# Will this change to a Trainium2 kernel pass its check?

The kernel runs 3 model parts in a row (bitnet, griffin, tinyllama) on the 8 cores of one Trainium2 chip. It is written with Tile and Bass and kept as a source tree under src/, which a build step joins into one file. The check builds it, runs it in the instruction-level simulator with the race detector on, and compares the outputs with a reference. The source before the change passes.

## The change

~~~diff
--- a/src/bitnet/load.py
+++ b/src/bitnet/load.py
@@ -1,5 +1,5 @@
 from concourse import bass
-from src.bitnet.config import CHUNKS, FF_BLOCKS, FF_OWN, FF_TAIL, HALF_T, T, TAIL_AT, UP_AT
+from src.bitnet.config import CHUNKS, FF_BLOCKS, FF_OWN, FF_TAIL, HALF_T, KV_OWN, T, TAIL_AT, UP_AT
 from src.common.dims import CORES, P, blocks
 def chunks(w, cols):
     return w[:, cols].rearrange("(k p) n -> p k n", p=P)
@@ -8,8 +8,9 @@
 def extra(core):
     return bass.ds(core.quad * P + 2048, P)
 def inputs(k):
-    x, g = k.ins["bitnet_x"], k.ar.sb("b_ga")
-    k.stream.load(g, [(g[:], k.ins["bitnet_g_a"].rearrange("(p k) -> p k", p=P))], "small")
+    x = k.ins["bitnet_x"]
+    k.cols.add("b_ga", k.ins["bitnet_g_a"].rearrange("(k p) -> k p", p=P))
+    k.cols.load("rows0", k.nc.scalar)
     for b, (a, m) in enumerate(blocks(T)):
         t = k.ar.sb(("b_x0", "b_x1", "b_x2r")[b])
         k.stream.load(t, [(t[:], x[a : a + m, :])])
@@ -31,11 +32,11 @@
     k.cols.add("b_gm", gm[bass.ds(k.core.quad + 16, 1), :])
 def kv(k):
     t = k.ar.sb("b_wkv")
-    k.stream.load(t, [(t[:, s], k.ins[f"bitnet_w_{n}"].rearrange("(p k) n -> p (k n)", p=P)) for s, n in enumerate("kv")])
+    k.stream.load(t, [(t[:, :, s], chunks(k.ins[f"bitnet_w_{n}"], slice(0, KV_OWN))) for s, n in enumerate("kv")])
 def queries(k):
     w = k.ins["bitnet_w_q"]
     for name, cols in (("b_wq", own(k.core)), ("b_wqx", extra(k.core))):
-        k.stream.load(k.ar.sb(name), [(k.ar.sb(name)[:], w[:, cols].rearrange("(p k) n -> p k n", p=P))])
+        k.stream.load(k.ar.sb(name), [(k.ar.sb(name)[:], chunks(w, cols))])
 def out(k):
     for name, cols in (("b_wo", own(k.core)), ("b_wox", extra(k.core))):
         k.stream.load(k.ar.sb(name), [(k.ar.sb(name)[:], chunks(k.ins["bitnet_w_o"], cols))])
@@ -56,13 +57,14 @@
     t, u = k.ar.sb(name), k.ar.sb(last)
     k.stream.load(t, [(t[:, r], body[:, r, :, cols]) for r in range(CORES)], after=after)
     k.stream.load(u, [(u[:], tail[:, :, cols])], after=after)
-def down(k, after):
-    down_part(k, "b_wd", "b_wdt", own(k.core), after)
+def down(k):
+    down_part(k, "b_wd", "b_wdt", own(k.core), None)
+def down_extra(k, after):
     down_part(k, "b_wdx", "b_wdtx", extra(k.core), after)
 def clear(k):
     nc, ar = k.nc, k.ar
     nc.gpsimd.memset(ar.sb("b_rope")[64:, :, 2, :], 0.0)
-    nc.gpsimd.memset(ar.sb("b_kvrow")[64:, :, 2, :], 0.0)
+    nc.gpsimd.memset(ar.sb("b_kvrow")[64:, 2, :], 0.0)
     for i in range(2):
         for at in (FF_OWN, UP_AT - 16):
             nc.gpsimd.memset(ar.sb(f"b_wgu{i}")[:, :, at : at + 16], 0.0)
--- a/src/bitnet/norm_in.py
+++ b/src/bitnet/norm_in.py
@@ -10,20 +10,20 @@
     for c in range(CHUNKS):
         ps = ar.bank(c % 4, (P, T), k.f32)
         for b, (a, m) in enumerate(blocks(T)):
-            nc.tensor.matmul(ps[:, a : a + m], x_rows(k, b)[:, c::CHUNKS], ar.sb("ident")[:m, :m], start=True, stop=True)
+            nc.tensor.matmul(ps[:, a : a + m], x_rows(k, b)[:, c * P : c * P + P], ar.sb("ident")[:m, :m], start=True, stop=True)
         warm(nc, ar, 7, 1, 256)
-        gain = ar.sb("b_ga32")[:, c : c + 1]
+        gain = k.cols.col("b_ga", c)
         if c % 5 in (1, 3):
             nc.scalar.activation(ar.sb("b_xT")[:, c, :], ps[:], ACT.Copy, scale=gain)
         else:
             nc.vector.tensor_scalar(ar.sb("b_xT")[:, c, :], ps[:], gain, None, ALU.mult)
-def gains(k):
-    k.nc.vector.tensor_copy(k.ar.sb("b_ga32")[:], k.ar.sb("b_ga")[:])
 def stats(k):
     nc, ar = k.nc, k.ar
-    st = ar.sb("b_stat")
-    for b, (_, m) in enumerate(blocks(T)):
-        nc.scalar.activation(ar.sb("b_junk")[:m, :], x_rows(k, b)[:], ACT.Square, accum_out=st[:m, b : b + 1])
+    st, junk = ar.sb("b_stat"), ar.sb("b_junk")
+    for b in range(2):
+        nc.scalar.activation(junk[:, b, :], x_rows(k, b)[:], ACT.Square, accum_out=st[:, b : b + 1])
+    x = x_rows(k, 2)[:]
+    nc.vector.scalar_tensor_tensor(junk[:64, 2, :], x, 1.0, x, ALU.mult, ALU.mult, accum_out=st[:64, 2:3])
     rsqrt_mean(nc, ar, st[:, 3:6], st[:, 0:3], T, D, EPS)
 def rope_tables(k):
     nc, ar = k.nc, k.ar
--- a/src/bitnet/plan.py
+++ b/src/bitnet/plan.py
@@ -6,9 +6,11 @@
     Item("b_x0", (P, D), BF, LOAD, B_IN),
     Item("b_x1", (P, D), BF, LOAD, B_IN),
     Item("b_x2r", (64, D), BF, LOAD, B_IN),
-    Item("b_junk", (P, D), BF, LOAD, B_IN),
-    Item("b_ga", (P, CHUNKS), BF, LOAD, B_IN),
-    Item("b_ga32", (P, CHUNKS), F32, LOAD, B_IN),
+    Item("b_junk", (P, 3, D), BF, B_IN, B_IN),
+    Item("b_wkv", (P, CHUNKS, 2, KV_OWN), BF, LOAD, B_KV),
+    Item("b_kvrow", (P, 3, 2 * KV_OWN), BF, LOAD, B_Q),
+    Item("b_kall", (P, 3, 640), BF, B_Q, B_Q),
+    Item("b_vall", (P, 3, 640), BF, B_Q, B_Q),
     Item("b_xown", (P, 2, 256), BF, LOAD, B_Q),
     Item("b_xownb", (64, 256), BF, LOAD, B_Q),
     Item("b_xext", (80, 2, P), BF, LOAD, B_Q),
@@ -20,18 +22,16 @@
     Item("b_cosq", (P, T), F32, B_IN, B_ATTN),
     Item("b_sinq", (P, T), F32, B_IN, B_ATTN),
     Item("b_turn", (P, T), F32, B_Q, B_ATTN, 4),
-    Item("b_wkv", (P, 2, CHUNKS * KV_OWN), BF, LOAD, B_KV),
     Item("b_wq", (P, CHUNKS, 256), BF, LOAD, B_Q),
     Item("b_wqx", (P, CHUNKS, P), BF, LOAD, B_ATTN),
     Item("b_wo", (P, CHUNKS, 256), BF, LOAD, B_OUT),
     Item("b_wox", (P, CHUNKS, P), BF, LOAD, B_OUT),
     Item("b_wgu0", (P, 10, UP_AT + FF_BLOCKS * P), BF, LOAD, B_UP),
     Item("b_wgu1", (P, 10, UP_AT + FF_BLOCKS * P), BF, LOAD, B_UP),
-    Item("b_wd", (P, CORES, FF_BLOCKS, 256), BF, B_OUT, B_DOWN),
+    Item("b_wd", (P, CORES, FF_BLOCKS, 256), BF, B_Q, B_DOWN),
     Item("b_wdx", (P, CORES, FF_BLOCKS, P), BF, B_OUT, B_DOWN),
-    Item("b_wdt", (FF_TAIL, CORES, 256), BF, B_OUT, B_DOWN),
+    Item("b_wdt", (FF_TAIL, CORES, 256), BF, B_Q, B_DOWN),
     Item("b_wdtx", (FF_TAIL, CORES, P), BF, B_OUT, B_DOWN),
-    Item("b_kvrow", (P, 2, 3, KV_OWN), BF, LOAD, B_Q),
     Item("b_krow", (P, 3, 2, P), BF, B_Q, B_Q),
     Item("b_krot", (P, 3, 2, P), BF, B_Q, B_Q),
     Item("b_ktmp", (P, 4, 3, 2, 64), F32, B_Q, B_Q),
--- a/src/bitnet/qkv.py
+++ b/src/bitnet/qkv.py
@@ -7,20 +7,19 @@
     nc, ar = k.nc, k.ar
     w, own = ar.sb("b_wkv"), ar.sb("b_kvrow")
     for b, (a, m) in enumerate(blocks(T)):
-        ps = ar.bank((6, 7, 0)[b], (P, 2, KV_OWN), k.f32)
-        accumulate(nc, ps[:m], [(ar.sb("b_xT")[:, c, a : a + m], w[:, :, c * KV_OWN : (c + 1) * KV_OWN]) for c in range(CHUNKS)])
-        src = ps[:m].rearrange("p s n -> p s n")
-        nc.vector.tensor_scalar(own[:m, :, b, :], src, ar.sb("b_stat")[:m, 3 + b : 4 + b], None, ALU.mult)
-    for s in range(2):
-        k.ex.send(landing(k)[:, s], own[:, s], "R p b c -> S p b (R c)")
-def landing(k):
-    return k.ar.sb("ex_b")[:, : 2 * 3 * 640].rearrange("p (s b n) -> p s b n", s=2, b=3)
+        ps = ar.bank((6, 5, 0)[b], (P, 2 * KV_OWN), k.f32)
+        accumulate(nc, ps[:m], [(ar.sb("b_xT")[:, c, a : a + m], w[:, c].rearrange("p s n -> p (s n)")) for c in range(CHUNKS)])
+        nc.vector.tensor_scalar(own[:m, b, :], ps[:m], ar.sb("b_stat")[:m, 3 + b : 4 + b], None, ALU.mult)
+    k.marks["kv"] = k.ex.gather(k.ex.view("ex_b", 6 * KV_OWN), own[:].rearrange("p b n -> p (b n)"))
 def pick(k):
-    nc, ar, got = k.nc, k.ar, landing(k)
-    for s, (name, copy) in enumerate((("b_krow", nc.vector.tensor_copy), ("b_v", nc.gpsimd.tensor_copy))):
-        t = ar.sb(name)
-        copy(t[:, :, 0, :], got[:, s, :, bass.ds(k.core.pair * P, P)])
-        copy(t[:, :, 1, :], got[:, s, :, 512:640])
+    nc, ar = k.nc, k.ar
+    got = k.ex.view("ex_b", 6 * KV_OWN).rearrange("p r (b s n) -> p b r s n", b=3, s=2)
+    for s, (row, name, engine) in enumerate((("b_kall", "b_krow", nc.vector), ("b_vall", "b_v", nc.gpsimd))):
+        every, t = ar.sb(row), ar.sb(name)
+        for b in range(3):
+            engine.tensor_copy(every[:, b].rearrange("p (r n) -> p r n", r=8), got[:, b, :, s, :])
+        engine.tensor_copy(t[:, :, 0, :], every[:, :, bass.ds(k.core.pair * P, P)])
+        engine.tensor_copy(t[:, :, 1, :], every[:, :, 512:640])
 def turn_keys(k):
     nc, ar = k.nc, k.ar
     row, out, tmp = (ar.sb(n) for n in ("b_krow", "b_krot", "b_ktmp"))
--- a/src/common/consts.py
+++ b/src/common/consts.py
@@ -9,6 +9,7 @@
         Item("ones32", (P, P), F32, 0, last),
         Item("tri", (P, P), BF, 0, last),
         Item("expo", (P, 4), F32, 0, last),
+        Item("rows0", (P, P), BF, 0, 1),
         Item("rows", (P, P), BF, 0, 4),
         Item("cols", (P, P), F32, 0, last),
     ]
@@ -36,11 +37,11 @@
         self.pieces.append((self._take(name, rows.shape[0]), rows))
     def repeat(self, name, row, times):
         self.pieces.append((self._take(name, 1), row.unsqueeze(1).broadcast_to([1, times, row.shape[1]])))
-    def load(self, rows):
+    def load(self, rows, engine):
         t = self.ar.sb(rows)
         for at, src in self.pieces:
             dst = t[at, :] if len(src.shape) == 2 else t[at, :].rearrange("r (i n) -> r i n", i=src.shape[1])
-            self.nc.gpsimd.dma_start(out=dst, in_=src)
+            engine.dma_start(out=dst, in_=src)
         self.pieces = []
     def turn(self, rows, bank):
         a, n = self.first, self.n - self.first
--- a/src/schedule.py
+++ b/src/schedule.py
@@ -29,7 +29,7 @@
     load.gains(k)
     g_load.columns(k)
     t_load.columns(k)
-    k.cols.load("rows")
+    k.cols.load("rows", k.nc.gpsimd)
 def tables_of_all(k):
     rates.columns(k)
     proj.zero_pad(k)
@@ -38,10 +38,11 @@
     tables.zero_queries(k)
 def bitnet(k):
     start(k)
-    norm_in.gains(k)
+    k.cols.turn("rows0", 7)
     norm_in.turn_x(k)
     norm_in.stats(k)
     qkv.kv(k)
+    load.down(k)
     later_columns(k)
     norm_in.rope_tables(k)
     weave = Weave()
@@ -55,7 +56,8 @@
     attend.run(k, weave)
     k.cols.turn("rows", 1)
     out.run(k)
-    load.down(k, k.marks["x2"])
+    consts.warm(k.nc, k.ar, 4, 6)
+    load.down_extra(k, k.marks["x2"])
     for t, name in (("g_wu", "w_u"), ("g_wy", "w_y"), ("g_wr", "w_r"), ("g_wi", "w_i")):
         g_load.weight(k, t, name)
     up.run(k)
@@ -67,9 +69,10 @@
     k.nc.scalar.preload_act_table(ACT.Gelu_apprx_tanh)
 def griffin(k):
     proj.run(k)
+    consts.warm(k.nc, k.ar, 4, 10)
     g_load.weight(k, "g_wd", "w_mdown", k.marks["u"])
     gates.run(k)
-    t_load.cache(k, "t_k", "tinyllama_k_past", k.marks["g"])
+    t_load.cache(k, "t_k", "tinyllama_k_past")
     down.rows(k)
     g_out.run(k)
     t_load.cache(k, "t_v", "tinyllama_v_past", k.marks["x2b"])
@@ -83,16 +86,16 @@
     cache.turn_keys(k, range(6, 12))
     g_down.rows(k)
     t_enter.mine(k)
+    down.send(k)
+    g_down.send(k)
     t_enter.rstd(k)
     t_qkv.queries(k)
     t_qkv.keys(k)
     t_qkv.values(k)
-    down.send(k)
-    g_down.send(k)
+    down.store(k)
+    g_down.store(k)
     t_attend.run(k)
     t_out.send_mix(k)
-    down.store(k)
-    g_down.store(k)
     t_out.project(k)
     t_out.finish(k)
 def run(k):
~~~

## Review

Which files make up src/, so that the code behind the memory plan and the exchange can be found?

~~~text
$ wc -l src/*
    1 src/NAME
   78 src/bitnet/attend.py
   20 src/bitnet/blocks.py
   15 src/bitnet/config.py
   47 src/bitnet/down.py
   68 src/bitnet/load.py
   54 src/bitnet/norm_in.py
   34 src/bitnet/out.py
   59 src/bitnet/plan.py
   60 src/bitnet/qkv.py
   45 src/bitnet/up.py
  206 src/build.py
   57 src/common/arena.py
   56 src/common/consts.py
   18 src/common/dims.py
   29 src/common/exchange.py
   19 src/common/kit.py
   31 src/common/matmul.py
   27 src/common/norms.py
    6 src/common/order.py
    2 src/common/stages.py
   17 src/common/stream.py
   16 src/common/weave.py
    8 src/griffin/config.py
   33 src/griffin/down.py
   19 src/griffin/enter.py
   33 src/griffin/gates.py
   12 src/griffin/load.py
   22 src/griffin/out.py
   31 src/griffin/plan.py
   53 src/griffin/proj.py
   13 src/griffin/rates.py
   28 src/griffin/up.py
   25 src/main.py
  102 src/schedule.py
   65 src/tinyllama/attend.py
   12 src/tinyllama/cache.py
   11 src/tinyllama/config.py
   25 src/tinyllama/enter.py
   23 src/tinyllama/load.py
   31 src/tinyllama/out.py
   39 src/tinyllama/plan.py
   38 src/tinyllama/qkv.py
   26 src/tinyllama/tables.py
 1614 total
~~~

The listing gave the file names, among them src/common/arena.py with 57 lines. How does the arena place items, and what happens when two items overlap or when the memory runs out?

~~~text
$ cat -n src/common/arena.py | sed -n '1,57p'
1	from dataclasses import dataclass
2	from src.common.dims import row_bytes
3	SBUF_BYTES = 190 * 1024
4	BANK_BYTES = 2048
5	BANKS = 8
6	ALIGN = 64
7	@dataclass(frozen=True)
8	class Item:
9	    name: str
10	    shape: tuple
11	    dtype: object
12	    first: int
13	    last: int
14	    copies: int = 1
15	    def one(self):
16	        return -(-row_bytes(self.shape, self.dtype) // ALIGN) * ALIGN
17	    def bytes(self):
18	        return self.one() * self.copies
19	def pack(items):
20	    placed, offsets = [], {}
21	    for it in sorted(items, key=lambda i: (-i.bytes(), i.first, i.name)):
22	        live = sorted((o, o + n) for o, n, a, b in placed if a <= it.last and it.first <= b)
23	        at = 0
24	        for lo, hi in live:
25	            if lo - at >= it.bytes():
26	                break
27	            at = max(at, hi)
28	        assert at + it.bytes() <= SBUF_BYTES, f"arena: no room for {it.name} at {at}, {it.bytes()} bytes"
29	        assert it.name not in offsets, f"arena: {it.name} is listed twice"
30	        offsets[it.name] = at
31	        placed.append((at, it.bytes(), it.first, it.last))
32	    return offsets
33	class Arena:
34	    def __init__(self, tc, stack, items):
35	        self.items = {it.name: it for it in items}
36	        self.offsets = pack(items)
37	        self.pool = stack.enter_context(tc.sbuf_pool(name="arena", bufs=1))
38	        self.banks = stack.enter_context(tc.psum_pool(name="banks", bufs=1))
39	        self.tiles, self.turn, self.made = {}, {}, 0
40	    def _tile(self, it, copy):
41	        self.made += 1
42	        tag = f"{it.name}_{self.made}"
43	        return self.pool.tile(list(it.shape), it.dtype, name=tag, tag=tag, offset=self.offsets[it.name] + copy * it.one())
44	    def sb(self, name):
45	        if name not in self.tiles:
46	            self.tiles[name] = self._tile(self.items[name], 0)
47	        return self.tiles[name]
48	    def next(self, name):
49	        it = self.items[name]
50	        n = self.turn.get(name, 0)
51	        self.turn[name] = n + 1
52	        return self._tile(it, n % it.copies)
53	    def bank(self, k, shape, dtype):
54	        assert k * BANK_BYTES + row_bytes(shape, dtype) <= BANKS * BANK_BYTES, shape
55	        self.made += 1
56	        tag = f"bank{k}_{self.made}"
57	        return self.banks.tile(list(shape), dtype, name=tag, tag=tag, offset=k * BANK_BYTES)
~~~

The listing names src/common/exchange.py with 29 lines. How do gather and send place data, and which semaphores or waits do they use?

~~~text
$ cat -n src/common/exchange.py | sed -n '1,29p'
1	from src.common.arena import Item
2	from src.common.dims import BF, CORES, F32, GROUPS, P
3	from src.common.order import wait_for
4	from src.common.stages import LAST, LOAD
5	SENDS = 40
6	BUFFERS = {"ex_a": (P, 9216, BF), "ex_b": (P, 9216, BF), "ex_t": (48, 2560, BF), "ex_p0": (CORES, 320, F32), "ex_p1": (CORES, 320, F32)}
7	ITEMS = [Item(n, (p, c), t, LOAD, LAST) for n, (p, c, t) in BUFFERS.items()]
8	class Exchange:
9	    def __init__(self, tc, stack, arena):
10	        self.tc, self.ar = tc, arena
11	        bufs = [arena.sb(n)[:] for n in BUFFERS]
12	        self.cc = stack.enter_context(tc.collective(replica_groups=GROUPS, shared_outs=bufs, sems=SENDS))
13	        self.free = list(self.cc.sems)
14	    def view(self, name, width, at=0, rows=None):
15	        buf = self.ar.sb(name)
16	        n = buf.shape[0] if rows is None else rows
17	        return buf[:n, at : at + CORES * width].rearrange("p (r f) -> p r f", r=CORES)
18	    def send(self, every, mine, pattern, after=None):
19	        sem = self.free.pop(0)
20	        inc = self.cc.remote_dma_broadcast_einops(every, mine, remote_sem=sem, repeat=pattern)
21	        if after is not None:
22	            wait_for(self.tc, self.cc.last_trigger, after, "the landing bytes are free")
23	        sent = self.cc.last_trigger
24	        self.cc.wait_inc(sem, inc, acquire=[every])
25	        return sent
26	    def gather(self, every, mine, after=None):
27	        return self.send(every, mine, "R p f -> S p R f", after)
28	    def stack(self, every, mine, after=None):
29	        return self.send(every, mine, "R p f -> S (R p) f", after)
~~~

The listing names src/bitnet/plan.py with 59 lines, whose items the change moves and resizes. Which items does it list, with which sizes and spans of stages?

~~~text
$ cat -n src/bitnet/plan.py | sed -n '1,59p'
1	from src.bitnet.config import CHUNKS, D, FF_BLOCKS, FF_TAIL, HALF_T, KV_OWN, OWN, T, UP_AT
2	from src.common.arena import Item
3	from src.common.dims import BF, CORES, F32, P
4	from src.common.stages import B_ATTN, B_DOWN, B_IN, B_KV, B_OUT, B_Q, B_UP, G_OUT, LOAD, T_OUT
5	ITEMS = [
6	    Item("b_x0", (P, D), BF, LOAD, B_IN),
7	    Item("b_x1", (P, D), BF, LOAD, B_IN),
8	    Item("b_x2r", (64, D), BF, LOAD, B_IN),
9	    Item("b_junk", (P, D), BF, LOAD, B_IN),
10	    Item("b_ga", (P, CHUNKS), BF, LOAD, B_IN),
11	    Item("b_ga32", (P, CHUNKS), F32, LOAD, B_IN),
12	    Item("b_xown", (P, 2, 256), BF, LOAD, B_Q),
13	    Item("b_xownb", (64, 256), BF, LOAD, B_Q),
14	    Item("b_xext", (80, 2, P), BF, LOAD, B_Q),
15	    Item("b_xT", (P, CHUNKS, T), BF, B_IN, B_ATTN),
16	    Item("b_xres", (P, OWN), F32, B_IN, B_OUT),
17	    Item("b_stat", (P, 16), F32, LOAD, B_DOWN),
18	    Item("b_rope", (P, 2, 3, 64), BF, LOAD, B_Q),
19	    Item("b_rstd", (P, T), F32, B_IN, B_Q),
20	    Item("b_cosq", (P, T), F32, B_IN, B_ATTN),
21	    Item("b_sinq", (P, T), F32, B_IN, B_ATTN),
22	    Item("b_turn", (P, T), F32, B_Q, B_ATTN, 4),
23	    Item("b_wkv", (P, 2, CHUNKS * KV_OWN), BF, LOAD, B_KV),
24	    Item("b_wq", (P, CHUNKS, 256), BF, LOAD, B_Q),
25	    Item("b_wqx", (P, CHUNKS, P), BF, LOAD, B_ATTN),
26	    Item("b_wo", (P, CHUNKS, 256), BF, LOAD, B_OUT),
27	    Item("b_wox", (P, CHUNKS, P), BF, LOAD, B_OUT),
28	    Item("b_wgu0", (P, 10, UP_AT + FF_BLOCKS * P), BF, LOAD, B_UP),
29	    Item("b_wgu1", (P, 10, UP_AT + FF_BLOCKS * P), BF, LOAD, B_UP),
30	    Item("b_wd", (P, CORES, FF_BLOCKS, 256), BF, B_OUT, B_DOWN),
31	    Item("b_wdx", (P, CORES, FF_BLOCKS, P), BF, B_OUT, B_DOWN),
32	    Item("b_wdt", (FF_TAIL, CORES, 256), BF, B_OUT, B_DOWN),
33	    Item("b_wdtx", (FF_TAIL, CORES, P), BF, B_OUT, B_DOWN),
34	    Item("b_kvrow", (P, 2, 3, KV_OWN), BF, LOAD, B_Q),
35	    Item("b_krow", (P, 3, 2, P), BF, B_Q, B_Q),
36	    Item("b_krot", (P, 3, 2, P), BF, B_Q, B_Q),
37	    Item("b_ktmp", (P, 4, 3, 2, 64), F32, B_Q, B_Q),
38	    Item("b_kT", (P, 2, T), BF, B_Q, B_ATTN),
39	    Item("b_v", (P, 3, 2, P), BF, B_Q, B_ATTN),
40	    Item("b_qT", (P, 3, T), BF, B_Q, B_ATTN),
41	    Item("b_qx", (P, HALF_T), BF, B_Q, B_ATTN),
42	    Item("b_masks", (80, 2, 2, T), BF, LOAD, B_IN),
43	    Item("b_maskx", (80, 2, T), BF, LOAD, B_ATTN),
44	    Item("b_p", (P, T), BF, B_ATTN, B_ATTN, 6),
45	    Item("b_pT", (P, 3, P), BF, B_ATTN, B_ATTN, 3),
46	    Item("b_soft", (P, 4), F32, B_ATTN, B_ATTN, 6),
47	    Item("b_mix", (P, OWN), BF, B_ATTN, B_OUT),
48	    Item("b_x2", (P, OWN), F32, B_OUT, B_DOWN),
49	    Item("b_x2g", (P, OWN), BF, B_OUT, B_UP),
50	    Item("b_sq", (P, OWN), BF, B_OUT, B_OUT),
51	    Item("b_part", (1, T), F32, B_OUT, B_UP),
52	    Item("b_rstd2", (P, T), F32, B_UP, B_UP),
53	    Item("b_act", (P, 3, T), F32, B_UP, B_UP, 2),
54	    Item("b_hid", (P, FF_BLOCKS, T), BF, B_UP, B_DOWN),
55	    Item("b_hidt", (FF_TAIL, T), BF, B_UP, B_DOWN),
56	    Item("b_y", (P, OWN), BF, B_DOWN, G_OUT),
57	    Item("b_yrow", (P, 3, 256), BF, B_DOWN, T_OUT),
58	    Item("b_yrowx", (80, 2, P), BF, B_DOWN, T_OUT),
59	]
~~~

In arena.py the offset of an item depends on the items placed before it, the larger ones first, and on their spans, so a resized or moved item can shift those placed after it; plan.py shows the spans. How does src/bitnet/norm_in.py use x, the gains, the banks and the junk tile?

~~~text
$ cat -n src/bitnet/norm_in.py | sed -n '1,54p'
1	from src.bitnet.config import CHUNKS, D, EPS, SCALE, T
2	from src.common.consts import warm
3	from src.common.dims import ACT, ALU, BF, P, blocks
4	from src.common.matmul import Turns
5	from src.common.norms import columns_to_rows, rsqrt_mean
6	def x_rows(k, b):
7	    return k.ar.sb(("b_x0", "b_x1", "b_x2r")[b])
8	def turn_x(k):
9	    nc, ar = k.nc, k.ar
10	    for c in range(CHUNKS):
11	        ps = ar.bank(c % 4, (P, T), k.f32)
12	        for b, (a, m) in enumerate(blocks(T)):
13	            nc.tensor.matmul(ps[:, a : a + m], x_rows(k, b)[:, c::CHUNKS], ar.sb("ident")[:m, :m], start=True, stop=True)
14	        warm(nc, ar, 7, 1, 256)
15	        gain = ar.sb("b_ga32")[:, c : c + 1]
16	        if c % 5 in (1, 3):
17	            nc.scalar.activation(ar.sb("b_xT")[:, c, :], ps[:], ACT.Copy, scale=gain)
18	        else:
19	            nc.vector.tensor_scalar(ar.sb("b_xT")[:, c, :], ps[:], gain, None, ALU.mult)
20	def gains(k):
21	    k.nc.vector.tensor_copy(k.ar.sb("b_ga32")[:], k.ar.sb("b_ga")[:])
22	def stats(k):
23	    nc, ar = k.nc, k.ar
24	    st = ar.sb("b_stat")
25	    for b, (_, m) in enumerate(blocks(T)):
26	        nc.scalar.activation(ar.sb("b_junk")[:m, :], x_rows(k, b)[:], ACT.Square, accum_out=st[:m, b : b + 1])
27	    rsqrt_mean(nc, ar, st[:, 3:6], st[:, 0:3], T, D, EPS)
28	def rope_tables(k):
29	    nc, ar = k.nc, k.ar
30	    rows = ar.bank(4, (P, T), k.f32)
31	    columns_to_rows(nc, ar, rows, ar.sb("b_stat")[:, 3:6], T)
32	    rstd = ar.sb("b_rstd")
33	    nc.vector.tensor_scalar(rstd[:], rows[:], SCALE, None, ALU.mult)
34	    for i, name in enumerate(("b_cosq", "b_sinq")):
35	        ps = ar.bank(5 + i, (P, T), BF)
36	        for h in range(2):
37	            for b, (a, m) in enumerate(blocks(T)):
38	                nc.tensor.transpose(ps[64 * h : 64 * h + 64, a : a + m], ar.sb("b_rope")[:m, i, b, :], ar.sb("ident")[:m, :m])
39	        nc.vector.tensor_tensor(ar.sb(name)[:], ps[:], rstd[:], ALU.mult)
40	    nc.vector.tensor_scalar(ar.sb("b_sinq")[64:], ar.sb("b_sinq")[64:], -1.0, None, ALU.mult)
41	def residual(k):
42	    nc, ar = k.nc, k.ar
43	    turns = Turns(nc, ar, (5, 6))
44	    out = ar.sb("b_xres")
45	    for j in range(2):
46	        ps = turns.bank((P, T))
47	        for b, (a, m) in enumerate(blocks(T)):
48	            rows = ar.sb("b_xown")[:, b, :] if b < 2 else ar.sb("b_xownb")[:]
49	            turns.turn(ps[:, a : a + m], rows[:, j * P : (j + 1) * P])
50	        turns.leave(out[:, j * T : (j + 1) * T], ps[:])
51	    ps = turns.bank((P, 160))
52	    for b in range(2):
53	        turns.turn(ps[:, 80 * b : 80 * b + 80], ar.sb("b_xext")[:, b, :])
54	    turns.leave(out[:, 2 * T :], ps[:])
~~~

In exchange.py send adds a wait for the landing bytes solely when after is given. How does src/bitnet/qkv.py use the landing bytes, the banks and the column order of q, k and v?

~~~text
$ cat -n src/bitnet/qkv.py | sed -n '1,60p'
1	from concourse import bass
2	from src.bitnet.blocks import mine
3	from src.bitnet.config import CHUNKS, KV_OWN, T
4	from src.common.dims import ALU, BF, P, blocks
5	from src.common.matmul import Sum, accumulate
6	def kv(k):
7	    nc, ar = k.nc, k.ar
8	    w, own = ar.sb("b_wkv"), ar.sb("b_kvrow")
9	    for b, (a, m) in enumerate(blocks(T)):
10	        ps = ar.bank((6, 7, 0)[b], (P, 2, KV_OWN), k.f32)
11	        accumulate(nc, ps[:m], [(ar.sb("b_xT")[:, c, a : a + m], w[:, :, c * KV_OWN : (c + 1) * KV_OWN]) for c in range(CHUNKS)])
12	        src = ps[:m].rearrange("p s n -> p s n")
13	        nc.vector.tensor_scalar(own[:m, :, b, :], src, ar.sb("b_stat")[:m, 3 + b : 4 + b], None, ALU.mult)
14	    for s in range(2):
15	        k.ex.send(landing(k)[:, s], own[:, s], "R p b c -> S p b (R c)")
16	def landing(k):
17	    return k.ar.sb("ex_b")[:, : 2 * 3 * 640].rearrange("p (s b n) -> p s b n", s=2, b=3)
18	def pick(k):
19	    nc, ar, got = k.nc, k.ar, landing(k)
20	    for s, (name, copy) in enumerate((("b_krow", nc.vector.tensor_copy), ("b_v", nc.gpsimd.tensor_copy))):
21	        t = ar.sb(name)
22	        copy(t[:, :, 0, :], got[:, s, :, bass.ds(k.core.pair * P, P)])
23	        copy(t[:, :, 1, :], got[:, s, :, 512:640])
24	def turn_keys(k):
25	    nc, ar = k.nc, k.ar
26	    row, out, tmp = (ar.sb(n) for n in ("b_krow", "b_krot", "b_ktmp"))
27	    lo, hi = row[:, :, :, :64], row[:, :, :, 64:]
28	    cos, sin = (ar.sb("b_rope")[:, i].unsqueeze(2).broadcast_to([P, 3, 2, 64]) for i in range(2))
29	    nc.vector.tensor_tensor(tmp[:, 0], hi, sin, ALU.mult)
30	    nc.vector.tensor_tensor(tmp[:, 1], lo, cos, ALU.mult)
31	    nc.vector.tensor_tensor(out[:, :, :, :64], tmp[:, 1], tmp[:, 0], ALU.subtract)
32	    nc.vector.tensor_tensor(tmp[:, 2], lo, sin, ALU.mult)
33	    nc.vector.tensor_tensor(tmp[:, 3], hi, cos, ALU.mult)
34	    nc.vector.tensor_tensor(out[:, :, :, 64:], tmp[:, 3], tmp[:, 2], ALU.add)
35	    for g in range(2):
36	        ps = ar.bank(2 + g, (P, T), BF)
37	        for b, (a, m) in enumerate(blocks(T)):
38	            nc.tensor.transpose(ps[:, a : a + m], out[:m, b, g, :], ar.sb("ident")[:m, :m])
39	        nc.scalar.copy(ar.sb("b_kT")[:, g, :], ps[:])
40	def rotate(k, out, ps, cos, sin):
41	    nc, ar = k.nc, k.ar
42	    a, b = ar.next("b_turn"), ar.next("b_turn")
43	    nc.vector.tensor_tensor(a[:], ps[:], cos[:], ALU.mult)
44	    nc.vector.tensor_tensor(b[:64], ps[64:], sin[64:], ALU.mult)
45	    nc.vector.tensor_tensor(b[64:], ps[:64], sin[:64], ALU.mult)
46	    nc.gpsimd.tensor_tensor(out, a[:], b[:], ALU.add)
47	def queries(k, j):
48	    ar = k.ar
49	    ps = ar.bank((6, 7, 5)[j], (P, T), k.f32)
50	    s = Sum(k.nc, ps[:], CHUNKS)
51	    w = ar.sb("b_wqx") if j == 2 else ar.sb("b_wq")[:, :, j * P : j * P + P]
52	    def piece(c):
53	        def go():
54	            s.add([(w[:, i, :], ar.sb("b_xT")[:, i, :]) for i in range(c, c + 4)])
55	            if c + 4 == CHUNKS:
56	                rotate(k, ar.sb("b_qT")[:, j, :], ps, ar.sb("b_cosq"), ar.sb("b_sinq"))
57	                if j == 2:
58	                    k.nc.vector.tensor_copy(ar.sb("b_qx")[:], mine(k, ar.sb("b_qT")[:, 2, :]))
59	        return go
60	    return [piece(c) for c in range(0, CHUNKS, 4)]
~~~

plan.py gives b_masks the last stage B_IN, while the change now loads b_wd from stage B_Q on. Where does src/bitnet/attend.py create and read b_masks and b_maskx, and which banks does it use?

~~~text
$ cat -n src/bitnet/attend.py | sed -n '1,78p'
1	from concourse import bass
2	from src.bitnet.blocks import PARTS
3	from src.bitnet.config import HALF_T, OWN, T
4	from src.common.consts import MASKED
5	from src.common.dims import ACT, ALU, AXIS_X, BF, P, blocks
6	from src.common.matmul import accumulate
7	from src.common.weave import in_steps
8	def masks(k):
9	    nc, ar = k.nc, k.ar
10	    both = ar.sb("b_masks")
11	    nc.gpsimd.memset(both[:], 0.0)
12	    for h in range(2):
13	        for b in range(2):
14	            one = both[:, h, b, :]
15	            nc.gpsimd.affine_select(one, one, [[-1, T]], ALU.is_ge, MASKED, base=HALF_T * h + 80 * b, channel_multiplier=1)
16	    nc.gpsimd.tensor_copy(ar.sb("b_maskx")[:], both[:, bass.ds(k.core.half, 1), :, :].squeeze(1))
17	class Unit:
18	    def __init__(self, k, n, q, kT, v, mask, out):
19	        self.k, self.n, self.q, self.kT, self.v, self.mask, self.out = k, n, q, kT, v, mask, out
20	        self.m, self.keys = q.shape[1], kT.shape[1]
21	    def score(self):
22	        k, m, keys = self.k, self.m, self.keys
23	        nc, ar = k.nc, k.ar
24	        at, rows = self.mask
25	        self.s = ar.bank(self.n % 2, (P, T), k.f32)
26	        nc.tensor.matmul(self.s[:m, :keys], self.q, self.kT, start=True, stop=False)
27	        nc.tensor.matmul(self.s[:m, at : at + rows.shape[1]], ar.sb("ident")[:m, :m], rows, start=False, stop=True)
28	    def soft(self):
29	        k, m, keys = self.k, self.m, self.keys
30	        nc, ar = k.nc, k.ar
31	        self.st, self.e = ar.next("b_soft"), ar.next("b_p")
32	        nc.vector.reduce_max(self.st[:m, 0:1], self.s[:m, :keys], AXIS_X, negate=True)
33	        bias, total = self.st[:m, 0:1], self.st[:m, 1:2]
34	        nc.scalar.activation(self.e[:m, :keys], self.s[:m, :keys], ACT.Exp, bias=bias, accum_out=total)
35	    def turn(self):
36	        k, m, keys = self.k, self.m, self.keys
37	        nc, ar = k.nc, k.ar
38	        p = ar.next("b_p")
39	        nc.vector.reciprocal(self.st[:m, 2:3], self.st[:m, 1:2])
40	        nc.vector.tensor_scalar(p[:m, :keys], self.e[:m, :keys], self.st[:m, 2:3], None, ALU.mult)
41	        self.pT, ps = ar.next("b_pT"), ar.bank(2 + self.n % 2, (P, 3, P), BF)
42	        parts = blocks(keys)
43	        for c, (a, w) in enumerate(parts):
44	            nc.tensor.transpose(ps[:w, c, :m], p[:m, a : a + w], ar.sb("ident")[:m, :m])
45	        full = sum(w == P for _, w in parts)
46	        copy = nc.vector.tensor_copy if self.n % 2 else nc.scalar.copy
47	        copy(self.pT[:, :full, :m], ps[:, :full, :m])
48	        if full < len(parts):
49	            w = parts[-1][1]
50	            copy(self.pT[:w, full, :m], ps[:w, full, :m])
51	    def mix(self):
52	        k, m = self.k, self.m
53	        mix = k.ar.bank(4, (P, P), k.f32)
54	        accumulate(k.nc, mix[:, :m], [(self.v[:w, c, :], self.pT[:w, c, :m]) for c, (_, w) in enumerate(blocks(self.keys))])
55	        k.nc.scalar.copy(self.out, mix[:, :m])
56	def units(k):
57	    ar, out = k.ar, []
58	    for j in range(2):
59	        for a, m in blocks(T):
60	            q, to = ar.sb("b_qT")[:, j, a : a + m], ar.sb("b_mix")[:, j * T + a : j * T + a + m]
61	            mask = (a, ar.sb("tri")[:m, :m])
62	            out.append(Unit(k, len(out), q, ar.sb("b_kT")[:, 0, : a + m], ar.sb("b_v")[:, :, 0, :], mask, to))
63	    for b in range(2):
64	        at = slice(80 * b, 80 * b + 80)
65	        q, to = ar.sb("b_qx")[:, at], ar.sb("b_mix")[:, PARTS[2]][:, at]
66	        out.append(Unit(k, len(out), q, ar.sb("b_kT")[:, 1, :], ar.sb("b_v")[:, :, 1, :], (0, ar.sb("b_maskx")[:, b, :]), to))
67	    return out
68	def run(k, weave):
69	    us = units(k)
70	    def mix(i):
71	        us[i].mix()
72	        if i in (2, 5, 7):
73	            j = (2, 5, 7).index(i)
74	            k.marks["mix"] = k.ex.gather(k.ex.view("ex_a", OWN)[:, :, PARTS[j]], k.ar.sb("b_mix")[:, PARTS[j]])
75	    def score(i):
76	        us[i].score()
77	        weave.fill()
78	    in_steps([score, lambda i: us[i].soft(), lambda i: us[i].turn(), mix], len(us))
~~~

The spans hold for masks, since b_masks is read at attend.py lines 15 and 16, both in masks. The change adds a warm in bank 4 after out.run and sends b_wd in before it. Which banks, tiles and marks does src/bitnet/out.py use?

~~~text
$ cat -n src/bitnet/out.py | sed -n '1,34p'
1	from src.bitnet.blocks import PARTS, mine, moving, parts, three_blocks
2	from src.bitnet.config import D, EPS, HALF_T, OWN, T
3	from src.common import norms
4	from src.common.dims import ACT, ALU, P
5	from src.common.matmul import Sum, accumulate
6	def run(k):
7	    nc, ar = k.nc, k.ar
8	    x2, x2g, sq, res = (parts(ar.sb(n)) for n in ("b_x2", "b_x2g", "b_sq", "b_xres"))
9	    acts = moving(k.ex.view("ex_a", OWN))
10	    landing = k.ex.view("ex_b", OWN)
11	    ps = [ar.bank((6, 7, 5)[j], (P, T), k.f32) for j in range(3)]
12	    def leave(j):
13	        got = ps[j][:] if j < 2 else mine(k, ps[j])
14	        nc.vector.tensor_tensor(x2[j], got, res[j], ALU.add)
15	        nc.vector.tensor_scalar(x2g[j], x2[j], k.cols.col("b_gm", j), None, ALU.mult)
16	        k.marks["x2"] = k.ex.gather(landing[:, :, PARTS[j]], x2g[j])
17	        nc.scalar.activation(sq[j], x2[j], ACT.Square)
18	    def pairs(j):
19	        w = ar.sb("b_wo")[:, :, j * P : j * P + P] if j < 2 else ar.sb("b_wox")
20	        return [[(w[:, c, :], a) for c, a in part] for part in acts]
21	    three_blocks([Sum(nc, p[:], 20) for p in ps], pairs, leave)
22	    part = ar.bank(4, (1, T + HALF_T), k.f32)
23	    one = ar.sb("ones")[:, :1]
24	    accumulate(nc, part[:, :T], [(one, sq[j]) for j in range(2)])
25	    accumulate(nc, part[:, T:], [(one, sq[2])])
26	    nc.vector.tensor_copy(ar.sb("b_part")[:], part[:, :T])
27	    half = mine(k, ar.sb("b_part"))
28	    nc.vector.tensor_tensor(half, half, part[:, T:], ALU.add)
29	    k.ex.stack(ar.sb("ex_p0")[:, :T], ar.sb("b_part")[:])
30	def rstd_sum(k):
31	    ar = k.ar
32	    norms.rstd_sum(k.nc, ar, ar.sb("ex_p0")[:, :T], ar.sb("b_stat")[:, 6:9], T, D, EPS, 4)
33	def rstd_spread(k):
34	    norms.rstd_spread(k.nc, k.ar, k.ar.sb("b_rstd2"), k.ar.sb("b_stat")[:, 6:9], T, 4)
~~~

Within run, out.py last uses bank 4 at line 28, before the added warm; rstd_sum and rstd_spread pass bank 4 on at lines 32 and 34. Which size constants does src/bitnet/config.py give?

~~~text
$ grep -rnE 'accum_out|scalar_tensor_tensor|cols\.add|cols\.repeat|OWN|^FF_|^T, |row_bytes|^UP_AT|^TAIL_AT|^HALF_T|^CHUNKS|b_xT' src/bitnet/config.py
1:T, D = 320, 2560
2:CHUNKS = D // 128
4:HALF_T = T // 2
7:OWN = 2 * T + HALF_T
8:KV_OWN = 80
10:FF_OWN = FF // 8
11:FF_BLOCKS = FF_OWN // 128
12:FF_TAIL = FF_OWN - 128 * FF_BLOCKS
14:TAIL_AT = 128 * FF_BLOCKS
15:UP_AT = TAIL_AT + 128
~~~

Offsets still need the sizes of every item. Which items does src/griffin/plan.py list?

~~~text
$ cat -n src/griffin/plan.py | sed -n '1,31p'
1	from src.common.arena import Item
2	from src.common.dims import BF, CORES, F32, P
3	from src.common.stages import B_DOWN, B_UP, G_DOWN, G_GATE, G_OUT, G_PROJ, G_UP, T_OUT
4	from src.griffin.config import CHUNKS, FF_BLOCKS, FF_OWN, OWN, T, TAPS
5	ITEMS = [
6	    Item("g_wu", (P, CHUNKS, 256), BF, B_UP, G_PROJ),
7	    Item("g_wy", (P, CHUNKS, 256), BF, B_UP, G_PROJ),
8	    Item("g_wr", (P, CHUNKS, 256), BF, B_UP, G_GATE),
9	    Item("g_wi", (P, CHUNKS, 256), BF, B_UP, G_GATE),
10	    Item("g_wo", (P, CHUNKS, 256), BF, B_UP, G_OUT),
11	    Item("g_wg", (P, CHUNKS, FF_OWN), BF, B_DOWN, G_UP),
12	    Item("g_wm", (P, CHUNKS, FF_OWN), BF, B_DOWN, G_UP),
13	    Item("g_wd", (P, CORES * FF_BLOCKS, 256), BF, B_DOWN, G_DOWN),
14	    Item("g_col", (P, 32), F32, B_DOWN, G_DOWN),
15	    Item("g_xg", (P, OWN), BF, B_DOWN, G_PROJ),
16	    Item("g_sq", (P, OWN), BF, B_DOWN, G_OUT),
17	    Item("g_part", (1, T), F32, B_DOWN, G_UP),
18	    Item("g_rstd", (P, T), F32, G_PROJ, G_UP),
19	    Item("g_pad", (P, 2, T + TAPS - 1), F32, B_DOWN, G_PROJ),
20	    Item("g_tmp", (P, T), F32, G_PROJ, G_UP, 6),
21	    Item("g_side", (P, 2, T), F32, G_PROJ, G_GATE),
22	    Item("g_u", (P, 2, T), F32, G_PROJ, G_GATE),
23	    Item("g_ub", (P, OWN), BF, G_PROJ, G_GATE),
24	    Item("g_gate", (P, 7, T), F32, G_GATE, G_GATE, 2),
25	    Item("g_mix", (P, OWN), BF, G_GATE, G_OUT),
26	    Item("g_x2", (P, OWN), F32, G_OUT, G_DOWN),
27	    Item("g_x2g", (P, OWN), BF, G_OUT, G_UP),
28	    Item("g_hid", (P, FF_BLOCKS, T), BF, G_UP, G_DOWN),
29	    Item("g_y", (P, OWN), BF, G_DOWN, T_OUT),
30	    Item("g_yrow", (P, 2, 256), BF, G_DOWN, T_OUT),
31	]
~~~

The new stats uses scalar_tensor_tensor with accum_out and two mult operations. Do other passing lines of src use scalar_tensor_tensor with accum_out and the same operations, and who reads b_xT and marks["kv"]?

~~~text
$ grep -rnE 'accum_out|scalar_tensor_tensor|"b_xT"|marks\["kv"\]' src
src/griffin/gates.py:26:    nc.vector.scalar_tensor_tensor(iu, ti, 1.0, ar.sb("g_u")[:, j, :], ALU.add, ALU.mult)
src/griffin/gates.py:30:    nc.vector.scalar_tensor_tensor(feed, iu, 0.5, left, ALU.mult, ALU.mult)
src/griffin/proj.py:46:        nc.vector.scalar_tensor_tensor(out, pad[:, i : i + T], k.cols.col("g_taps", 2 * i + j), out, ALU.mult, ALU.add)
src/griffin/rates.py:8:    nc.vector.scalar_tensor_tensor(size, rate, -1.0, rate, ALU.mult, ALU.max)
src/griffin/rates.py:11:    nc.vector.scalar_tensor_tensor(soft, rate, 0.0, soft, ALU.max, ALU.add)
src/griffin/out.py:12:        nc.vector.scalar_tensor_tensor(x2, ps[:], k.cols.col("g_b_o", j), y[j][:, :T], ALU.add, ALU.add)
src/tinyllama/tables.py:15:    nc.vector.scalar_tensor_tensor(ar.sb("t_rot")[:], turn, k.cols.col("t_sin"), tmp, ALU.mult, ALU.add)
src/tinyllama/attend.py:20:    nc.scalar.activation(ar.sb("t_p")[:rows, rb, :], s[:rows], ACT.Exp, bias=top, accum_out=total)
src/tinyllama/attend.py:48:    nc.vector.scalar_tensor_tensor(pick, ps[:rows], inv, own, ALU.mult, ALU.mult)
src/tinyllama/qkv.py:12:    nc.vector.scalar_tensor_tensor(qb[:], ps[:], SCALE, rstd, ALU.mult, ALU.mult)
src/bitnet/norm_in.py:17:            nc.scalar.activation(ar.sb("b_xT")[:, c, :], ps[:], ACT.Copy, scale=gain)
src/bitnet/norm_in.py:19:            nc.vector.tensor_scalar(ar.sb("b_xT")[:, c, :], ps[:], gain, None, ALU.mult)
src/bitnet/norm_in.py:26:        nc.scalar.activation(ar.sb("b_junk")[:m, :], x_rows(k, b)[:], ACT.Square, accum_out=st[:m, b : b + 1])
src/bitnet/plan.py:15:    Item("b_xT", (P, CHUNKS, T), BF, B_IN, B_ATTN),
src/bitnet/up.py:12:    nc.vector.scalar_tensor_tensor(a, gate, 0.0, rstd[:rows, :], ALU.max, ALU.mult)
src/bitnet/attend.py:34:        nc.scalar.activation(self.e[:m, :keys], self.s[:m, :keys], ACT.Exp, bias=bias, accum_out=total)
src/bitnet/qkv.py:11:        accumulate(nc, ps[:m], [(ar.sb("b_xT")[:, c, a : a + m], w[:, :, c * KV_OWN : (c + 1) * KV_OWN]) for c in range(CHUNKS)])
src/bitnet/qkv.py:54:            s.add([(w[:, i, :], ar.sb("b_xT")[:, i, :]) for i in range(c, c + 4)])
~~~

The grep over src showed no other scalar_tensor_tensor with accum_out and no reader of marks["kv"], so the question whether the accumulation adds stays open. b_xT is read at qkv.py lines 11 and 54, where both weight orders changed along with x and the gain. Does the changed kernel pass the check?

## Verdict

1. Contraction order: x, gain, kv and q weights all move to (k p), and both readers of b_xT (qkv.py 11, 54) follow. One gather lands 8*480=3840 columns of ex_b, and pick restores rank order.
2. ex_b reuse: out.py 16 gathers there without after. Its sums need the mixes of every core, and those need b_kT and b_v, made from pick's copies.
3. Memory: b_wd and b_wdt now start at B_Q. By arena.py 21 to 31 b_wd lands at 100864 to 113152, on bytes of b_wkv and b_x0, last used in kv and stats, traced before load.down. The larger items placed by hand end at 168960. Later stages were only estimated.
4. Banks: run of out.py leaves bank 4 at line 28, before the added warm.
5. Weightiest and open: whether accum_out of scalar_tensor_tensor adds instead of reducing with op1. No line read decides it; likely it adds.

Forecast: passes.

## The check

~~~text
tile_stack_bitnet_griffin_tinyllama.py: 42 modules, 1456 lines
Relative error of output 0 in the simulator: 5.024e-03
Relative error of output 1 in the simulator: 6.490e-03
Relative error of output 2 in the simulator: 6.576e-03
1 passed
~~~

## What the pass rests on

The kernel passed with relative errors of at most 6.576e-03, which leaves the open accum_out question answered by values close to the reference. Does removing the t_arrived mark from the two ex_a gathers of src/bitnet/down.py, which the change moves earlier, break the kernel?

The mark t_arrived holds both ex_a gathers of bitnet/down.py until the t_xg rows of every core have landed, which shows that every core has read its hid columns of ex_a in griffin/down.py. Without it, Tile likely orders a send after the sending core's own reads of ex_a alone. b_yrow is ready since down.rows, so the rows can land in a peer's ex_a while its tensor engine still reads hid for g_down.run. The race detector should report that remote write against the read.

~~~diff
--- a/src/bitnet/down.py
+++ b/src/bitnet/down.py
@@ -31,7 +31,7 @@
     turns.leave(ar.sb("b_yrowx")[:].rearrange("p b n -> p (b n)"), ps[:80])
 def send(k):
     ar = k.ar
-    after = k.marks["t_arrived"]
+    after = None
     k.ex.gather(k.ex.view("ex_a", 768), ar.sb("b_yrow")[:].rearrange("p b n -> p (b n)"), after)
     k.ex.gather(k.ex.view("ex_a", 256, 6144, 80), ar.sb("b_yrowx")[:].rearrange("p b n -> p (b n)"), after)
 def store(k):
~~~

Data race: the race detector should report a RaceCondition on ex_a between a peer's remote write of b_yrow or b_yrowx and a tensor engine read of hid in griffin/down.py.

~~~text
tile_stack_bitnet_griffin_tinyllama.py: 42 modules, 1456 lines
E   concourse.bass_interp.WorkerRaceCondition: Worker process crashed during simulation: 1 (exit code 1), 2 (exit code 1), 3 (exit code 1), 4 (exit code 1), 5 (exit code 1), 6 (exit code 1), 7 (exit code 1), 8 (exit code 1)
E   Worker 1 raised bass_rust.RaceCondition: Multi-core race on ex_a_1_107: prior op issued by core 0, current op issued by core 7 (detected on core 0)
E   WRITE(ex_a_1_107) without proper synchronization with prior op READ(ex_a_1_107) which is core 0 PE instruction #2055, but this WRITE is only synchronized with core 0 PE instructions through #1979.
E   Prior Instruction I-1963 :  PE Matmult out=[dt.float32@bank3_287_1925_set:[[256, 128], [1, 256]]] in=[dt.bfloat16@ex_a_1_107_set+5376:[[9216, 128], [1, 256]], dt.bfloat16@g_wd_235_1470_set+5504:[[8192, 128], [1, 128]]] start_tensor_calc=False stop_tensor_calc=False tile_size=(128, 128) tile_position=(0, 0) ldweights=False  layer=timed_kernel
E   Current Instruction I-2094 :  PL RemoteDMABroadcastHostgenTriggerAnt wait:S[DMAHOSTGEN1_88]>=112 out=[dt.bfloat16@ex_a_1_107_set:[[9216, 128], [1, 6144]]] in=[dt.bfloat16@b_yrow_244_1576_set:[[768, 128], [1, 768]]] contiguous_bytes=1536 remote_sem=129 remote_sem_name=collective_28_88 local_sem_update=SyncUpdate(sync_type='semaphore', id=165, ant_name='DMAHOSTGEN1_88', update_mode='sem-add-imm', update_value=16, update_reg=None) src_stride_d=0 src_stride_i=262144 src_stride_j=0 dst_stride_s=1536 dst_stride_i=262144 dst_stride_j=0 dim_i=128 dim_j=1 dst_shared=False cce=0 cce_dtype=0 replica_group_size=8 port_peer_only=False  layer=timed_kernel
E   Prior READ AP: PhysicalAccessPattern(ap=[[9216, 128], [1, 256]], offset=5376, dtype=dt.bfloat16, dynamic_ap_info=None, memref='ex_a_1_107', memsetref='ex_a_1_107_set', shape_register=None, bass_ap=None)
E   Current WRITE AP: PhysicalAccessPattern(ap=[[9216, 128], [1, 768]], offset=5376, dtype=dt.bfloat16, dynamic_ap_info=None, memref='ex_a_1_107', memsetref='ex_a_1_107_set', shape_register=None, bass_ap=None)
E   Shadow view of prior READ:1437
E   Shadow view of current WRITE:1536
E   Prior Instruction Traceback:
E     File "test_sim_stack_bitnet_griffin_tinyllama.py", line 1161, in test_tile_stack_bitnet_griffin_tinyllama
E       _rtest()
E     File "test_sim_stack_bitnet_griffin_tinyllama.py", line 867, in test_tile_stack_bitnet_griffin_tinyllama
E       _ret = tile_stack_bitnet_griffin_tinyllama_kernel(tc, ins, outs)
E     File "src/main.py:25, in tile_stack_bitnet_griffin_tinyllama_kernel
E       schedule__run(common_kit__Kit(tc, stack, ins, outs, arena))
E     File "src/schedule.py:104, in schedule__run
E       schedule__griffin(k)
E     File "src/schedule.py:83, in schedule__griffin
E       griffin_down__run(k, tinyllama_enter__ready)
E     File "src/griffin/down.py:13, in griffin_down__run
E       sums[j].add(part(i, j))
E     File "src/common/matmul.py:7, in add
E       self.nc.tensor.matmul(self.out, lhsT, rhs, start=self.done == 0, stop=self.done == self.n - 1)
E   Current Instruction Traceback:
E     File "test_sim_stack_bitnet_griffin_tinyllama.py", line 1161, in test_tile_stack_bitnet_griffin_tinyllama
E       _rtest()
E     File "test_sim_stack_bitnet_griffin_tinyllama.py", line 867, in test_tile_stack_bitnet_griffin_tinyllama
E       _ret = tile_stack_bitnet_griffin_tinyllama_kernel(tc, ins, outs)
E     File "src/main.py:25, in tile_stack_bitnet_griffin_tinyllama_kernel
E       schedule__run(common_kit__Kit(tc, stack, ins, outs, arena))
E     File "src/schedule.py:105, in schedule__run
E       schedule__tinyllama(k)
E     File "src/schedule.py:89, in schedule__tinyllama
E       bitnet_down__send(k)
E     File "src/bitnet/down.py:35, in bitnet_down__send
E       k.ex.gather(k.ex.view("ex_a", 768), ar.sb("b_yrow")[:].rearrange("p b n -> p (b n)"), after)
E     File "src/common/exchange.py:27, in gather
E       return self.send(every, mine, "R p f -> S p R f", after)
E     File "src/common/exchange.py:20, in send
...
E       trigger = self.tc.nc.gpsimd.remote_dma_broadcast_einops(
E     File "concourse/bass.py", line 830, in remote_dma_broadcast_einops
E   (The other workers' errors are in this exception's `raised`, and on stderr.)
1 failed
~~~

## Why

The changed kernel passed with relative errors of at most 6.576e-03. In src/bitnet/down.py, send hands the mark t_arrived to both gathers into ex_a. With None in its place for both, the detector reported a RaceCondition on ex_a: core 7's gather of b_yrow writes bytes that a matmul of core 0, from src/griffin/down.py line 13, reads; the write was synchronized with core 0's PE only through #1979, while the read is #2055. That run bears out the mark for the b_yrow gather. It does not isolate the b_yrowx gather, the placement of b_wd or accum_out. In these runs, the b_yrow gather into ex_a held with the wait on t_arrived and raced with a peer's matmul read without it.

Read before the verdict: src/common/arena.py:1-57, src/common/exchange.py:1-29, src/bitnet/plan.py:1-59, src/bitnet/norm_in.py:1-54, src/bitnet/qkv.py:1-60, src/bitnet/attend.py:1-78, src/bitnet/out.py:1-34, src/griffin/plan.py:1-31.
